# Will this change to a Trainium2 kernel pass its check?

The kernel runs 3 model parts in a row (starcoder3, gmlpb, pe) on the 8 cores of one Trainium2 chip. It is written with Tile and Bass and kept as a source tree under src/, which a build step joins into one file. The check builds it, runs it in the instruction-level simulator with the race detector on, and compares the outputs with a reference. The source before the change passes.

## The change

~~~diff
--- a/src/gmlp/enter.py
+++ b/src/gmlp/enter.py
@@ -41,7 +41,7 @@
         for j in range(3):
             c = 1536 * side + 512 * j
             i, ps = s.m["seeded"][j] if side else _seed(s, b, c, ring)
-            pe.wait(s.m["ghT"], s.m["win", b])
+            pe.wait(s.m["ghT"], s.m["win", b, side])
             for k in range(4):
                 for h in (0, 1):
                     last = pe.e.matmul(ps[64 * h : 64 * h + 64, :256], lhsT=s.ghT[:, k], rhs=s.win[b][:, k, c + 256 * h : c + 256 * h + 256], start=False, stop=k == 3)
--- a/src/gmlp/order.py
+++ b/src/gmlp/order.py
@@ -1,43 +1,45 @@
 from src.gmlp import enter, gate, plan, pos
 from src.pe import plan as eplan
 from src.star import down
-from src.star.order import fill, settle
+from src.star.order import fill
 def run(s):
     ring, big, s.down_ring = s.banks.ring(1, 2), s.banks.ring(3, 4, 0), s.banks.ring(5, 6, 7)
     x, ready = s.y0[:64, :512], list(s.m["y0", 0])
     for b in (0, 1):
         enter.norm_in(s, b, x, ready)
-        fill(s, 2)
         if b == 0:
-            down.own(s, 0, range(4, 5), s.down_ring, s.act)
+            down.send(s, 0, 4, 1)
+        fill(s, 11)
         enter.turn(s, b, ring)
         enter.seed(s, b, big)
+        fill(s, 2)
         enter.project(s, b, big)
         if b == 0:
-            win0_over = (s.pe, s.pe.n)
-            plan.load_win1(s, (2,), s.m["sv"])
+            plan.load_win1(s, 1, (0, 1), [s.m["sv"], (s.pe, s.pe.n)])
+            down.own(s, 0, range(4, 5), s.down_ring, s.act)
         else:
-            eplan.load(s, ("w_o",), s.m["sv"])
-        pos.turn(s, b, ring, s.act)
-        fill(s, 4 if b else 5)
+            down.settle(s)
+            down.send(s, 1, after=s.m["sv"])
+        fill(s, 8)
+        pos.turn(s, b, ring)
+        fill(s, 8)
         gate.mix(s, b, big)
         if b == 0:
-            plan.load_win1(s, (3,), s.m["gate"])
+            plan.load_win1(s, 1, (2, 3), [s.m["gate"]])
+            plan.load_win1(s, 0, range(4), ())
             plan.load_rest1(s)
+            down.send_rows(s, 0, [s.m["gate"]])
+        else:
+            down.send(s, 2, after=s.m["gate"])
         gate.seed(s, b, big, x, ready)
-        fill(s, 3)
+        fill(s, 15)
         out = (s.gX, s.y1)[b]
         ready = gate.leave(s, b, s.banks.ring(1, 2, 3), out)
-        if b == 0:
-            settle(s)
-            down.send_rows(s, 0)
-            s.sp.wait(win0_over, (s.pe, s.pe.n))
-            eplan.load(s, ("w_k", "w_q"), None)
         x = out
-    eplan.load(s, ("w_v",), s.m["gate"])
+    eplan.load(s, ("w_up",), [s.m["gate"]])
     gate.send(s, ready)
-    settle(s)
-    eplan.load(s, ("w_up", "w_down"), s.m["all1", 0])
+    down.settle(s)
+    eplan.load(s, ("w_down",), [s.m["all1", 0]])
     eplan.load_scale(s, s.els, "ls_a", None)
     eplan.load_scale(s, s.elm, "ls_m", None)
     s.m["block1_over"] = [(s.pe, s.pe.n), (s.dve, s.dve.n), (s.act, s.act.n)]
--- a/src/gmlp/plan.py
+++ b/src/gmlp/plan.py
@@ -2,9 +2,8 @@
 from src.common.plan import region
 from src.gmlp.config import N
 def place(s):
-    f, c, a = region(s, "F"), region(s, "C", 6144), region(s, "A")
-    s.win = [f.take("win0", [128, 4, 3072]), a.take("win1", [128, 4, 3072])]
-    s.wout = [c.take("wout0", [128, 12, 512]), a.take("wout1", [128, 12, 512])]
+    s.win = [region(s, "F").take(f"win{b}", [128, 4, 3072]) for b in (0, 1)]
+    s.wout = [region(s, "C", 6144).take("wout0", [128, 12, 512]), region(s, "E", 15360).take("wout1", [128, 12, 512])]
     d = region(s, "D")
     s.wpos_raw = d.take("wpos_raw", [128, 4, 512])
     old = region(s, "G", s.xown_byte)
@@ -22,7 +21,7 @@
     s.bin_rows, s.bout_rows = [s.rows_a, s.rows_c], [s.rows_a[96:97, :512], s.rows_a[96:97, 512:]]
 def load_first(s, after):
     st, ins = s.stream, s.ins
-    s.m["win", 0] = st.slices(s.win[0], rows(ins[N + "w_in0"]), 1, after)
+    s.m["win", 0, 0] = s.m["win", 0, 1] = st.slices(s.win[0], rows(ins[N + "w_in0"]), 1, after)
     s.m["wout", 0] = st.slices(s.wout[0], rows(ins[N + "w_out0"]), 6)
 def _rows(s, out, b):
     return [s.stream.load(out[32 * i : 32 * i + 1, :], b[i * 1024 : (i + 1) * 1024].unsqueeze(0)) for i in range(3)]
@@ -36,14 +35,13 @@
     s.m["gsbs"] = []
     for b in (0, 1):
         s.m["gsbs"] += [st.load(s.gs[b], ins[N + f"g_s{b}"].partition_broadcast(128)), st.load(s.bs[b], ins[N + f"b_s{b}"].partition_broadcast(128))]
-    load_win1(s, (0, 1), None)
-def load_win1(s, ks, after):
-    s.sp.wait(after)
-    w = rows(s.ins[N + "w_in1"])
+    s.m["wout", 1] = st.slices(s.wout[1], rows(ins[N + "w_out1"]), 6)
+def load_win1(s, side, ks, after):
+    s.sp.wait(*after)
+    w, c = rows(s.ins[N + "w_in1"]), slice(1536 * side, 1536 * side + 1536)
     for k in ks:
-        s.m.setdefault(("win", 1), []).append(s.stream.load(s.win[1][:, k : k + 1], w[:, k : k + 1]))
+        s.m.setdefault(("win", 1, side), []).append(s.stream.load(s.win[1][:, k : k + 1, c], w[:, k : k + 1, c]))
 def load_rest1(s):
     s.m["bin", 1] = _rows(s, s.rows_c, s.ins[N + "b_in1"])
     s.m["wpos", 1] = s.stream.load(s.wpos_raw, rows(s.ins[N + "w_pos1"]), s.m["pos_turned", 0])
-    s.m["wout", 1] = s.stream.slices(s.wout[1], rows(s.ins[N + "w_out1"]), 6)
 
--- a/src/gmlp/pos.py
+++ b/src/gmlp/pos.py
@@ -1,8 +1,9 @@
 from src.common.banks import half
-def turn(s, b, ring, clock):
+def turn(s, b, ring):
     pe, reads = s.pe, []
     s.m["posT", b] = []
     for p in range(4):
+        clock = (s.act, s.dve)[p % 2]
         i, ps = ring.take(pe)
         pe.wait(s.m["wpos", b], s.m["ident"])
         for r in range(4):
--- a/src/pe/mlp.py
+++ b/src/pe/mlp.py
@@ -32,7 +32,7 @@
                 last = pe.e.matmul(ps, lhsT=s.ehid[:, k, t * 128 : (t + 1) * 128], rhs=s.ew["w_down"][:, k, j * 512 : (j + 1) * 512], start=k == 0, stop=k == 3)
             done = pe.mark(last)
             clock = s.dve if t % 2 else s.act
-            clock.wait(done, *s.m["down_over"])
+            clock.wait(done, *s.m["block1_over"])
             out = s.epart[:, t, j * 512 : (j + 1) * 512]
             mark = clock.mark(clock.e.copy(out, ps) if clock is s.act else clock.e.tensor_copy(out, ps))
             ring.give(b, mark)
@@ -42,7 +42,7 @@
     dve = s.dve
     bias = (s.c["ones"][96:97, :48], s.rows_c[96:97, :], s.m["ebd"])
     b, ps, mark = fold_halves(s, s.egot, range(TILES), 512, [s.m["egot", 0], s.m["egot", 1]], ring, bias)
-    dve.wait(mark, s.m["els_m"], s.m["ex2s"], *s.m["down_over"])
+    dve.wait(mark, s.m["els_m"], s.m["ex2s"])
     for j in range(2):
         js = slice(512 * j, 512 * j + 512)
         m = dve.mark(dve.e.tensor_tensor(s.y2[:, js], ps[64 * j : 64 * j + 48, :], s.elm[:, js], ALU.mult))
--- a/src/pe/order.py
+++ b/src/pe/order.py
@@ -2,30 +2,34 @@
 from src.common.kit import ACT
 from src.pe import attend, enter, mlp, out, plan, qkv
 from src.star import down
-from src.star.order import fill, settle
+from src.star.order import fill
 def run(s):
     B = s.banks.ring
+    own = lambda j, ring=s.down_ring, clock=s.act: down.own(s, j, range(5), ring, clock)
     consts.build_late(s)
     s.preload(ACT.Exp)
     qkv.tables(s, B(1, 2))
-    fill(s, 4)
+    fill(s, 31)
+    own(1)
     enter.own_columns(s, s.pid["pool"])
     plan.store_y1(s)
+    down.send(s, 3, after=s.m["all1", 0])
     enter.normalise(s, [B(i) for i in (1, 2, 3, 4)])
-    settle(s)
-    for j in (1, 2, 3, 4):
-        down.send(s, j, after=s.m["all1", 0])
+    down.send(s, 4)
+    fill(s, 5)
     big, small = B(1, 2), B(3, 4)
-    sr, tr, mr = B(6, 7), B(3, 4), B(5)
+    sr, tr, mr = B(0, 7), B(3, 4), B(1)
     k, q = qkv.block(s, "w_k", big), qkv.block(s, "w_q", big)
     qkv.evacuate(s, "w_k", k, big, small)
     v = qkv.block(s, "w_v", big)
     qkv.evacuate(s, "w_q", q, big, small)
     qkv.evacuate(s, "w_v", v, big, small)
+    s.down_ring = B(5, 6, 2)
     for u in range(9):
         if u < 6:
             attend.scores(s, u, sr)
             attend.start(s, u, sr)
+            fill(s, 3)
         if 1 <= u < 7:
             attend.finish(s, u - 1)
         if u == 1:
@@ -37,26 +41,24 @@
     attend.send(s)
     s.preload(ACT.Gelu_apprx_tanh)
     fill(s, 99)
-    s.m["down_over"] = [(s.pe, s.pe.n)]
+    down.settle(s)
     own_ring, out_ring = B(0, 5), B(1, 2)
-    own = lambda j: down.own(s, j, range(5), own_ring, s.act)
-    own(1)
+    own(2, own_ring)
+    down.send_rows(s, 1, [s.m["emixall"]])
+    down.send(s, 5)
+    own(3, own_ring)
     out.weight_sums(s, B(4))
     for t in range(3):
         out.tile(s, t, out_ring)
     out.send_stats(s)
     out.send_x2(s, B(3))
-    own(2)
-    down.send_rows(s, 1)
-    own(3)
+    own(4, own_ring)
     out.statistics(s, [B(6), B(7)])
-    down.send(s, 5, after=s.m["eh2"])
+    down.send_rows(s, 2, [s.m["eh2"]])
     mlp.up(s, B(1, 2, 3, 4))
     out.send_residual(s)
-    own(4)
-    down.send_rows(s, 2)
+    own(5, own_ring)
+    down.send_rows(s, 3)
     mlp.down(s, B(4, 5, 6, 7))
-    own(5)
-    down.send_rows(s, 3)
     mlp.own(s, B(1, 2))
 
--- a/src/pe/plan.py
+++ b/src/pe/plan.py
@@ -1,26 +1,33 @@
 from src.common import softmax
 from src.common.clock import Ring
-from src.common.kit import F32, rows
+from src.common.kit import BF, F32, rows
 from src.common.plan import region
 from src.pe.config import N, T, D, TILES
 def place(s):
-    f, a, c, b = region(s, "F"), region(s, "A"), region(s, "C", 6144), region(s, "B")
-    s.ew = {n: f.take("e" + n, [128, k, m]) for n, k, m in (("w_k", 8, 128), ("w_q", 8, 128), ("w_v", 8, 128), ("w_o", 8, 128), ("w_up", 8, 512), ("w_down", 4, D))}
+    f, a, c, d = region(s, "F"), region(s, "A"), region(s, "C", 6144), region(s, "D")
+    s.ew = {n: a.take("e" + n, [128, k, m]) for n, k, m in (("w_k", 8, 128), ("w_q", 8, 128), ("w_v", 8, 128), ("w_o", 8, 128), ("w_up", 8, 512), ("w_down", 4, D))}
     s.all1 = c.take("all1", [128, 4, 512])
     s.emixall = c.take("emixall", [128, 8, T])
     s.els = c.take("els", [128, 128])
-    s.ehT, s.eh2, s.ex2s = a.take("ehT", [128, 8, T]), a.take("eh2", [128, 8, T]), a.take("ex2s", [48, 8, 128])
-    s.eq, s.ek, s.evT = (a.take(n, [128, T]) for n in ("eq", "ek", "evT"))
-    s.ev = a.take("ev", [128, TILES, 128])
-    s.exn = Ring([a.take(f"exn{i}", [128, 512]) for i in range(3)])
-    s.epT = Ring([a.take(f"epT{i}", [128, TILES, T]) for i in range(2)])
-    s.e_soft = softmax.rings(a, "esm", T)
-    s.emix, s.ehown = a.take("emix", [128, T]), a.take("ehown", [128, T])
-    s.ex2, s.exown = a.take("ex2", [128, TILES, 128]), a.take("exown", [128, TILES, 128])
-    s.ehid = a.take("ehid", [128, 4, T])
-    s.ehn = Ring([a.take(f"ehn{i}", [128, 128]) for i in range(2)])
+    under = lambda x, name, shape, dtype=F32: region(s, "F", x).take(name, shape, dtype)
+    at = a.at_ - a.first
+    s.etmp = Ring([region(s, "A", at + 3072 * i).take(f"etmp{i}", [128, 2, T], F32) for i in range(2)])
+    s.ehT, s.eh2 = a.take("ehT", [128, 8, T]), a.take("eh2", [128, 8, T])
+    s.erows = under(f.at_ - f.first, "erows", [2, 2, T], BF)
+    s.eq, s.ek, s.evT = (f.take(n, [128, T]) for n in ("eq", "ek", "evT"))
+    s.ev = f.take("ev", [128, TILES, 128])
+    s.espread = under(f.at_ - f.first, "espread", [128, 2, T])
+    s.exn = Ring([f.take(f"exn{i}", [128, 512]) for i in range(3)])
+    s.epT = Ring([f.take(f"epT{i}", [128, TILES, T]) for i in range(2)])
+    s.e_soft = softmax.rings(f, "esm", T)
+    s.ewide = [None, under(f.at_ - f.first, "ewide1", [128, TILES, 128], BF)]
+    s.ehown, s.emix = f.take("ehown", [128, T]), f.take("emix", [128, T])
+    s.ex2, s.exown = f.take("ex2", [128, TILES, 128]), f.take("exown", [128, TILES, 128])
+    s.ehid, s.ex2s = f.take("ehid", [128, 4, T]), f.take("ex2s", [48, 8, 128])
+    s.ehn = Ring([f.take(f"ehn{i}", [128, 128]) for i in range(2)])
+    assert f.at_ - f.first <= 24 * 1024
     s.ejunk = region(s, "F", 24 * 1024 + 1792).take("ejunk", [128, 128])
-    s.epart, s.egot, s.y2 = b.take("epart", [128, TILES, D]), b.take("egot", [128, TILES, D]), b.take("y2", [48, D])
+    s.epart, s.egot, s.y2 = d.take("epart", [128, TILES, D]), d.take("egot", [128, TILES, D]), d.take("y2", [48, D])
     s.elm = region(s, "E", 28672).take("elm", [48, D])
     s.ebo = region(s, "F", 24 * 1024 + 1536).take("ebo", [1, 128])
     s.all2 = [s.nc.dram_tensor(f"all2_{h}", [T, 512], s.y2.dtype) for h in range(2)]
@@ -30,13 +37,11 @@
     s.eraw = [g.take(f"eraw{i}", [128, TILES, 32]) for i in range(2)]
     q = region(s, "G", s.xown_byte, s.xown_byte + 4096)
     r = region(s, "G", s.xown_byte + 8192, s.q_byte)
-    s.ewide = [r.take("ewide0", [128, TILES, 128]), region(s, "A", 30592).take("ewide1", [128, TILES, 128])]
+    s.ewide[0] = r.take("ewide0", [128, TILES, 128])
     s.e_rope = [Ring([x.take(f"erope_{n}{i}", [128, T]) for i in range(2)]) for n, x in zip("sab", (q, q, r))]
     s.est, s.egot_st, s.etot = q.take("est", [128, TILES, 2], F32), q.take("egot_st", [128, 8, TILES, 2], F32), q.take("etot", [128, TILES, 2], F32)
-    s.etmp = Ring([region(s, "A", 3072 * i).take(f"etmp{i}", [128, 2, T], F32) for i in range(2)])
-    s.espread = region(s, "A", 17408).take("espread", [128, 2, T], F32)
     s.egb, s.egw, s.evals = q.take("egb", [128, 8, 2]), q.take("egw", [128, 4, 2], F32), q.take("evals", [128, TILES, 2], F32)
-    s.ehilo, s.erows = q.take("ehilo", [128, TILES, 2, 2]), region(s, "A", 14336).take("erows", [2, 2, T])
+    s.ehilo = q.take("ehilo", [128, TILES, 2, 2])
     s.esmall, s.eln = q.take("esmall", [128, 3, TILES], F32), q.take("eln", [128, TILES, 8], F32)
 def load_early(s, after):
     st, ins = s.stream, s.ins
@@ -44,7 +49,7 @@
     s.m["ebo"] = st.load(s.ebo, ins[N + "b_o"].unsqueeze(0))
     s.m["ebd"] = st.load(s.rows_c[96:97, :], ins[N + "b_down"].unsqueeze(0))
 def load(s, names, after):
-    s.sp.wait(after)
+    s.sp.wait(*after)
     for n in names:
         s.m["e", n] = s.stream.slices(s.ew[n], rows(s.ins[N + n]), 8)
 def load_scale(s, out, name, after):
--- a/src/star/down.py
+++ b/src/star/down.py
@@ -2,22 +2,22 @@
 from src.common.kit import ALU, rows
 from src.common.plan import region
 from src.star.config import N, CHUNKS, TILES, D
-GROUPS = ((0, 1), (1, 2), (3, 3))
+SLOTS = 3
 ROWS = ((0, 1), (1, 2), (3, 2), (5, 1))
 def place(s):
-    s.wd = region(s, "B").take("wd", [128, 6, D])
-    e = region(s, "E")
-    one = e.take("part1", [128, TILES, 1024])
+    b = region(s, "B")
+    s.wd = [b.take(f"wd{j}", [128, 6, 512]) for j in range(6)]
     s.bd80 = region(s, "E").take("bd80", [80, D])
-    s.part = [region(s, "E", 10240).take("part0", [128, TILES, 512]), one, e.take("part2", [128, TILES, 1536])]
+    s.part = [region(s, "E", 5120 * (j % SLOTS)).take(f"part{j}", [128, TILES, 512]) for j in range(6)]
     s.got = [region(s, "G", s.xown_byte).take("got0", [128, TILES, 512])]
-    d = region(s, "D")
-    s.got += [d.take(f"got{j}", [128, TILES, 512]) for j in range(1, 6)]
+    s.got += [region(s, "B", 6144 * (j - 1)).take(f"got{j}", [128, TILES, 512]) for j in range(1, 5)]
+    s.got += [region(s, "D", 14336).take("got5", [128, TILES, 512])]
     s.y0 = region(s, "C").take("y0", [80, D])
     s.all0 = [s.nc.dram_tensor(f"all0_{r}", [640, 512 * n], s.y0.dtype) for r, (_, n) in enumerate(ROWS)]
 def load(s, after):
     s.m["bd80"] = s.stream.load(s.bd80, s.ins[N + "b_down"].partition_broadcast(80), after)
-    s.m["wd"] = s.stream.slices(s.wd, rows(s.ins[N + "w_down"]), 1)
+    w = rows(s.ins[N + "w_down"])
+    s.m["wd"] = [s.stream.load(s.wd[j], w[:, :, 512 * j : 512 * j + 512]) for j in range(6)]
 def send_residual(s):
     s.m["x2s"] = s.exchange.scatter("x2", s.x2s, s.x2, "R (S p) i f -> S (i p) R f", [s.m["x2", t] for t in range(TILES)])
     s.m["residual_sent"] = s.exchange.read
@@ -27,33 +27,35 @@
     s.m["x2b"] = s.dve.mark(s.dve.e.tensor_tensor(x, x, s.bd80, ALU.add))
 def partial(s, j, t, ring, clock):
     pe = s.pe
-    g = next(i for i, (f, n) in enumerate(GROUPS) if f <= j < f + n)
-    at = 512 * (j - GROUPS[g][0])
     c = next(i for i, (f, n) in enumerate(CHUNKS) if f <= t < f + n)
     b, ps = ring.take(pe)
-    pe.wait(s.m["hid", c])
+    pe.wait(s.m["hid", c], s.m["wd"][j])
     for k in range(6):
-        pe.wait(s.m["wd"][k])
-        last = pe.e.matmul(ps, lhsT=s.hid[:, k, t * 128 : (t + 1) * 128], rhs=s.wd[:, k, j * 512 : (j + 1) * 512], start=k == 0, stop=k == 5)
+        if k:
+            yield
+        last = pe.e.matmul(ps, lhsT=s.hid[:, k, t * 128 : (t + 1) * 128], rhs=s.wd[j][:, k], start=k == 0, stop=k == 5)
     done = pe.mark(last)
     def empty():
-        over = (s.m["mixall_read"], s.m.get("x2b"), s.m["part_sent", 0] if g == 2 else None)
+        over = (s.m["mixall_read"], s.m.get("x2b"), s.m["part_sent", j - SLOTS] if j >= SLOTS else None)
         clock.wait(done, *over)
-        out = s.part[g][:, t, at : at + 512]
+        out = s.part[j][:, t]
         mark = clock.mark(clock.e.copy(out, ps) if clock is s.act else clock.e.tensor_copy(out, ps))
         ring.give(b, mark)
-        s.m.setdefault(("partial", g), {})[j, t] = mark
-    return empty
+        s.m["partial", j, t] = mark
+    s.unsettled = empty
+    yield
+def settle(s):
+    empty, s.unsettled = s.unsettled, None
+    if empty:
+        empty()
 def send(s, j, t0=0, n=TILES, after=None):
-    g, first = next((i, f) for i, (f, w) in enumerate(GROUPS) if f <= j < f + w)
-    at = slice(512 * (j - first), 512 * (j - first) + 512)
-    marks = [m for (jj, t), m in s.m["partial", g].items() if jj == j and t0 <= t < t0 + n]
+    marks = [s.m["partial", j, t] for t in range(t0, t0 + n)]
     if (j, t0) == (0, 0):
         marks.append(s.exchange.signal("free", [s.m["residual_sent"], *s.m["h_read"]]))
     tiles = slice(t0, t0 + n)
-    mark = s.exchange.scatter(f"dn{j}_{t0}", s.got[j][:, tiles], s.part[g][:, tiles, at], "R (S p) i f -> S (R p) i f", [*marks, after])
+    mark = s.exchange.scatter(f"dn{j}_{t0}", s.got[j][:, tiles], s.part[j][:, tiles], "R (S p) i f -> S (R p) i f", [*marks, after])
     s.m.setdefault(("got", j), []).append(mark)
-    s.m.setdefault(("part_sent", g), []).append(s.exchange.read)
+    s.m.setdefault(("part_sent", j), []).append(s.exchange.read)
 def own(s, j, tiles, ring, clock):
     js, first, rows = slice(j * 512, (j + 1) * 512), 16 * tiles[0], 16 * (tiles[-1] + 1)
     res = s.x2s.rearrange("p R f -> p (R f)")[:rows, js]
@@ -64,9 +66,9 @@
     ring.give(b, done)
     s.m["folded", j] = mark
     s.m["y0", j] = [*s.m.get(("y0", j), []), done]
-def send_rows(s, r):
+def send_rows(s, r, after=()):
     f, w = ROWS[r]
     out = s.all0[r][:, :].rearrange("(i s p) f -> s i p f", s=8, p=16)
-    ready = [m for j in range(f, f + w) for m in s.m["y0", j]]
+    ready = [*(m for j in range(f, f + w) for m in s.m["y0", j]), *after]
     s.m["all0", r] = s.exchange.to_root(f"y0_{r}", lambda rank: [(out[rank], s.y0[:, f * 512 : (f + w) * 512])], ready)
 
--- a/src/star/order.py
+++ b/src/star/order.py
@@ -16,7 +16,7 @@
     fold.build(s)
     qkv.pad_weights(s)
     s.m["half"] = s.pool.mark(s.pool.e.memset(s.half, -0.5))
-    s.turn_ring = B(5, 6, 7)
+    s.turn_ring, s.unsettled = B(5, 6, 7), None
     first.stats(s, 0)
     first.sum_on_act(s, 2)
     first.normalise(s, 0)
@@ -137,27 +137,28 @@
         up.block(s, 1, m, ring)
         if m == 4:
             for t in range(2):
-                down.partial(s, 0, t, s.down_ring, (s.dve, s.act)[t % 2])()
+                _partial(s, t)
             down.send(s, 0, 0, 2)
     up_over = [(s.pe, s.pe.n), (s.act, s.act.n)]
     for t in (2, 3):
-        down.partial(s, 0, t, s.down_ring, (s.dve, s.act)[t % 2])()
+        _partial(s, t)
     down.send(s, 0, 2, 2)
     gplan.load_second(s, up_over, s.m["got", 0])
     eplan.load_early(s, up_over)
-    s.bulk = iter([(0, 4)] + [(j, t) for j in range(1, 6) for t in range(5)])
-    fill(s, 1)
-    settle(s)
-    down.send(s, 0, 4, 1)
-    fill(s, 2)
+    eplan.load(s, ("w_k", "w_q", "w_v", "w_o"), ())
+    s.bulk = _bulk(s)
+    fill(s, 11)
     down.own(s, 0, range(4), s.down_ring, s.act)
+def _partial(s, t):
+    for _ in down.partial(s, 0, t, s.down_ring, (s.dve, s.act)[t % 2]):
+        pass
+    down.settle(s)
+def _bulk(s):
+    for j, t in [(0, 4)] + [(j, t) for j in range(1, 6) for t in range(5)]:
+        down.settle(s)
+        yield from down.partial(s, j, t, s.down_ring, s.act)
 def fill(s, n):
+    down.settle(s)
     for _ in range(n):
-        j, t = next(s.bulk, (None, None))
-        settle(s)
-        if j is None:
-            return
-        s.m["unsettled"] = down.partial(s, j, t, s.down_ring, s.act)
-def settle(s):
-    s.m.pop("unsettled", lambda: None)()
+        next(s.bulk, None)
 
~~~

## Review

The change moves many tiles between regions, splits w_down by columns, drops waits named down_over, and turns down.partial into a generator that fill steps through s.bulk. The tiles at stake lie in A, B, C, D, E, F and G. How does src/common/plan.py define the spans, and how long is each?

~~~text
$ cat -n src/common/plan.py | sed -n '1,60p'
1	from src.common.arena import Region
2	from src.common.kit import KB
3	SPANS = {
4	    "G": (0, 30),
5	    "A": (30, 66),
6	    "B": (66, 102),
7	    "C": (102, 120),
8	    "D": (120, 150),
9	    "E": (150, 180),
10	    "F": (180, 206),
11	}
12	def region(s, span, first=0, last=None):
13	    a, b = SPANS[span]
14	    return Region(s.arena, a * KB + first, a * KB + last if last else b * KB)
~~~

Spans are A 36, B 36, C 18, D 30, E 30, F 26 KB. The changed fill and bulk code stands in src/star/order.py. What does the order of the star block before and around the changed lines look like?

~~~text
$ cat -n src/star/order.py | sed -n '90,165p'
90	    for t, n in zip(s.raw_tables, ("cos", "sin")):
91	        s.m["tables_raw"] = raw.add(s.act.e.dma_start(out=t, in_=s.ins[N + n].rearrange("(p t) w -> p t w", p=128)), 16)
92	def _units(s):
93	    for u in range(18):
94	        if u < 15:
95	            attend.scores(s, u, s.score_ring)
96	            attend.start(s, u, s.score_ring)
97	        if u >= 3 and u % 3 == 2:
98	            attend.product(s, (u - 5) // 3, s.mix_ring)
99	            attend.send(s, (u - 5) // 3)
100	        if 1 <= u < 16:
101	            attend.finish(s, u - 1)
102	        if 2 <= u < 17:
103	            attend.turn(s, u - 2, s.flip_ring)
104	        yield
105	def back(s):
106	    B = s.banks.ring
107	    wo = B(0, 1)
108	    for _ in range(5):
109	        next(s.attention)
110	    for t in range(5):
111	        for third, _ in enumerate(out.tile(s, t, wo)):
112	            next(s.attention, None)
113	            if t in (2, 3) and third == 0:
114	                norm2.turn(s, t - 2, s.flip_ring)
115	        norm2.send_stats(s, t)
116	        if t:
117	            norm2.normalise(s, t - 1)
118	    s.preload(ACT.Gelu_apprx_tanh)
119	    s.m["mixall_read"] = [(s.pe, s.pe.n)]
120	    attention_over = [(s.pe, s.pe.n), (s.dve, s.dve.n), (s.act, s.act.n), (s.pool, s.pool.n), *s.m["mix_read"]]
121	    ring = B(2, 3, 4)
122	    up.block(s, 0, 0, ring)
123	    norm2.turn(s, 2, s.flip_ring)
124	    norm2.normalise(s, 4)
125	    up.block(s, 0, 1, ring)
126	    norm2.turn(s, 3, s.flip_ring)
127	    up.block(s, 0, 2, ring)
128	    norm2.turn(s, 4, s.flip_ring)
129	    down.send_residual(s)
130	    for m in range(3, 6):
131	        up.block(s, 0, m, ring)
132	    down.load(s, [s.m["h2", 4], *s.m["mixall_read"], *(s.m["acc", 1, j] for j in range(3)), s.m["vT", 1], s.m["kv_read", 1]])
133	    gplan.load_first(s, attention_over)
134	    down.add_bias(s)
135	    s.down_ring = B(5, 6, 7, 0)
136	    for m in range(6):
137	        up.block(s, 1, m, ring)
138	        if m == 4:
139	            for t in range(2):
140	                down.partial(s, 0, t, s.down_ring, (s.dve, s.act)[t % 2])()
141	            down.send(s, 0, 0, 2)
142	    up_over = [(s.pe, s.pe.n), (s.act, s.act.n)]
143	    for t in (2, 3):
144	        down.partial(s, 0, t, s.down_ring, (s.dve, s.act)[t % 2])()
145	    down.send(s, 0, 2, 2)
146	    gplan.load_second(s, up_over, s.m["got", 0])
147	    eplan.load_early(s, up_over)
148	    s.bulk = iter([(0, 4)] + [(j, t) for j in range(1, 6) for t in range(5)])
149	    fill(s, 1)
150	    settle(s)
151	    down.send(s, 0, 4, 1)
152	    fill(s, 2)
153	    down.own(s, 0, range(4), s.down_ring, s.act)
154	def fill(s, n):
155	    for _ in range(n):
156	        j, t = next(s.bulk, (None, None))
157	        settle(s)
158	        if j is None:
159	            return
160	        s.m["unsettled"] = down.partial(s, j, t, s.down_ring, s.act)
161	def settle(s):
162	    s.m.pop("unsettled", lambda: None)()
~~~

Open hazards: got1 to got4 lie over wd0 to wd3, written by other cores; win1 over win0; part slots reused; pe tiles over win1; epart over D tiles. Writes into tiles of other cores go through s.exchange. Where is it defined, and which lines call scatter, signal, to_root and gather-like methods?

~~~text
$ grep -rnE 'exchange|class Exchange' src
src/pe/mlp.py:40:        s.m["egot", j] = s.exchange.scatter(f"edn{j}", s.egot[:, :, j * 512 : (j + 1) * 512], s.epart[:, :, j * 512 : (j + 1) * 512], "R (S p) i f -> S (R p) i f", marks)
src/pe/mlp.py:52:        s.m["all2", j] = s.exchange.to_root(f"y2_{j}", lambda rank: [(out[rank], s.y2[:, js])], [mark])
src/pe/attend.py:36:    s.m["emixall"] = s.exchange.gather("emix", s.emixall, s.emix, "R p t -> S p R t", [s.m["emix", h] for h in (0, 1)])
src/pe/out.py:25:    s.m["est"] = s.exchange.gather("est", s.egot_st, s.est, "R p i t -> S p R i t", [s.m["ex2", t] for t in range(TILES)])
src/pe/out.py:27:    s.m["ex2s"] = s.exchange.scatter("ex2", s.ex2s, s.ex2, "R (S p) i f -> S (i p) R f", [s.m["ex2", t] for t in range(TILES)])
src/pe/out.py:39:    s.m["eh2"] = s.exchange.gather("eh", s.eh2, s.ehown, "R p t -> S p R t", [mark])
src/schedule.py:51:    s.pool.wait(*s.exchange.last)
src/common/state.py:4:from src.common.exchange import Exchange
src/common/state.py:17:        self.exchange = Exchange(tc, self.pool)
src/common/exchange.py:5:class Exchange:
src/gmlp/gate.py:30:    s.m["gate"] = s.exchange.scatter(f"gate{b}", s.gate, s.mixed, "R (S p) i f -> S (i p) R f", marks)
src/gmlp/gate.py:31:    s.m["mixed_free"] = [s.exchange.read]
src/gmlp/gate.py:71:        s.m["all1", first] = s.exchange.gather(f"y1_{first}", out, in_, "R (i p) f -> S (R p) i f", ready, p=16)
src/gmlp/enter.py:65:    s.m["sv"] = s.exchange.scatter(f"sv{b}", s.sv, v, "R (i p) (S f) -> S (R p) i f", [done], p=16)
src/gmlp/enter.py:66:    s.m["v_sent"] = s.exchange.read
src/star/down.py:22:    s.m["x2s"] = s.exchange.scatter("x2", s.x2s, s.x2, "R (S p) i f -> S (i p) R f", [s.m["x2", t] for t in range(TILES)])
src/star/down.py:23:    s.m["residual_sent"] = s.exchange.read
src/star/down.py:52:        marks.append(s.exchange.signal("free", [s.m["residual_sent"], *s.m["h_read"]]))
src/star/down.py:54:    mark = s.exchange.scatter(f"dn{j}_{t0}", s.got[j][:, tiles], s.part[g][:, tiles, at], "R (S p) i f -> S (R p) i f", [*marks, after])
src/star/down.py:56:    s.m.setdefault(("part_sent", g), []).append(s.exchange.read)
src/star/down.py:71:    s.m["all0", r] = s.exchange.to_root(f"y0_{r}", lambda rank: [(out[rank], s.y0[:, f * 512 : (f + w) * 512])], ready)
src/star/norm2.py:17:    s.m["stats", t] = s.exchange.gather(f"st{t}", s.norm_got[t], s.norm_st[:, t], "R p t -> S p R t", [s.m["x2", t]])
src/star/norm2.py:37:    s.m["h2", t] = s.exchange.gather(f"h{t}", s.h2[:, t], s.hown[t], "R p h t -> S p R h t", [mark])
src/star/norm2.py:38:    s.m["h_read"] = [*s.m.get("h_read", []), s.exchange.read]
src/star/attend.py:61:    s.m["mixall", t] = s.exchange.gather(f"mix{t}", s.mixall[t], s.mix[t], "R p h t -> S p R h t", [s.m["mix", t]])
src/star/attend.py:62:    s.m["mix_read"].append(s.exchange.read)
src/star/qkv.py:69:    s.m["kv_all", p] = s.exchange.to_group(f"kv{p}", parts_of, [mark])
src/star/qkv.py:70:    s.m["kv_read", p] = s.exchange.read
~~~

Sends run on s.pool. New hazard: the diff puts egot and got5 both in D, written by other cores. What orders scatter, gather, to_root and signal in src/common/exchange.py, and which counts do they wait on?

~~~text
$ cat -n src/common/exchange.py | sed -n '1,80p'
1	from concourse.replica_groups import CoreAddress, get_dma_mask_from_physical, logical_to_physical_core_id
2	from src.common.clock import Count
3	LANES = 6
4	ROOT_TOTAL = 96
5	class Exchange:
6	    def __init__(self, tc, pool):
7	        self.tc, self.pool, self.n = tc, pool, 0
8	        self.lanes = [Count(tc, f"sent{i}") for i in range(LANES)]
9	        self.last = [None] * LANES
10	    def _lane(self):
11	        i = self.n % LANES
12	        self.n += 1
13	        self.pool.wait(self.last[i])
14	        return i, self.lanes[i]
15	    def _send(self, name, out, in_, after, sizes, **form):
16	        arrived = Count(self.tc, "x_" + name)
17	        i, lane = self._lane()
18	        self.pool.wait(*after)
19	        self.pool.e.remote_dma_broadcast_einops(out, in_, arrived.sem, lane.sem, sizes=sizes or None, **form)
20	        self.last[i] = self.read = lane.expect(self.pool.e.remote_dma_broadcast_local_sem_inc)
21	        return arrived.expect(16)
22	    def signal(self, name, after=()):
23	        arrived = Count(self.tc, "x_" + name)
24	        i, lane = self._lane()
25	        self.pool.wait(*after)
26	        ins = self.pool.e.remote_sem_update_broadcast(arrived.sem, lane.sem).ins
27	        self.last[i] = lane.expect(ins.local_sem_inc())
28	        return arrived.expect(ins.remote_sem_inc())
29	    def gather(self, name, out, in_, pattern, after=(), **sizes):
30	        return self._send(name, out, in_, after, sizes, repeat=pattern)
31	    def scatter(self, name, out, in_, pattern, after=(), **sizes):
32	        return self._send(name, out, in_, after, sizes, rearrange=pattern)
33	    def to_root(self, name, parts_of, after=()):
34	        n = len(parts_of(0))
35	        return self._direct(name, lambda rank: [(0, out, in_) for out, in_ in parts_of(rank)], 16 * n, ROOT_TOTAL * n, after, True)
36	    def to_group(self, name, parts_of, after=()):
37	        near = lambda rank: [(4 * (rank // 4) + r, out, in_) for out, in_ in parts_of(rank) for r in range(4)]
38	        n = 16 * len(near(0))
39	        return self._direct(name, near, n, n, after, False)
40	    def _direct(self, name, sends_of, most, total, after, to_root):
41	        arrived = Count(self.tc, "x_" + name)
42	        i, lane = self._lane()
43	        local, arrivals = {}, [0] * 8
44	        for arm in self.pool.e.switch_core_id():
45	            for count, n in after:
46	                self.pool.e.wait_ge(count.sem, n)
47	            rank, base = arm.logical % 8, arm.logical - arm.logical % 8
48	            engines = 0
49	            for to, out, in_ in sends_of(rank):
50	                phys = logical_to_physical_core_id(base + to, arm.node_id_4)
51	                peer, mask = CoreAddress.from_physical(phys), get_dma_mask_from_physical(arm.pa.phys, phys)
52	                self.pool.e.remote_dma(out, in_, arrived.sem, lane.sem, peer.pnc, peer.rid, mask)
53	                engines += mask.bit_count()
54	                if rank not in local:
55	                    arrivals[to] += mask.bit_count()
56	            local[rank] = engines
57	            if engines < most:
58	                self.pool.e.nop().then_inc(lane.sem, most - engines)
59	            if to_root and rank:
60	                self.pool.e.nop().then_inc(arrived.sem, total)
61	        assert all(a == total or not a for a in arrivals), arrivals
62	        self.last[i] = self.read = lane.expect(most)
63	        return arrived.expect(total)
~~~

Exchange waits its lane and given marks on s.pool in order. By matmul counts of the fills, 11+11+2+8+8 ends j=1 before the gate of block 0 ends, so sv and gate of block 1 order got1 and got2. What do the gmlp gate lines read, write and wait for in src/gmlp/gate.py?

~~~text
$ cat -n src/gmlp/gate.py | sed -n '1,75p'
1	from src.common.banks import half
2	from src.common.kit import ALU, ACT
3	from src.common.vectors import col
4	from src.gmlp.config import N, P
5	def mix(s, b, ring):
6	    dve, pe, act = s.dve, s.pe, s.act
7	    full = [128, 4, 192]
8	    dve.wait(s.m["sv"], *s.m["gsbs"])
9	    dve.wait(dve.mark(dve.e.tensor_tensor(s.sv, s.sv, s.gs[b].unsqueeze(1).to_broadcast(full), ALU.mult)))
10	    ready = dve.mark(dve.e.tensor_tensor(s.sv, s.sv, s.bs[b].unsqueeze(1).to_broadcast(full), ALU.add))
11	    pe.wait(ready, *s.m["posT", b])
12	    marks = []
13	    for two in range(2):
14	        i, ps = ring.take(pe)
15	        for p in (2 * two, 2 * two + 1):
16	            o = ps[:, 192 * (p % 2) : 192 * (p % 2) + 192]
17	            for r in range(4):
18	                last = pe.e.matmul(o, lhsT=s.posT[b][:, r, p * 128 : (p + 1) * 128], rhs=s.sv[:, r], start=r == 0, stop=r == 3)
19	        done = pe.mark(last)
20	        clock = dve if two else act
21	        clock.wait(done, *s.m.get("mixed_free", []))
22	        for p in (2 * two, 2 * two + 1):
23	            o, bias = ps[:, 192 * (p % 2) : 192 * (p % 2) + 192], col(s, N + f"b_pos{b}", p)
24	            if clock is act:
25	                mark = act.mark(act.e.activation(s.mixed[:, p], o, ACT.Identity, bias=bias, scale=1.0))
26	            else:
27	                mark = dve.mark(dve.e.tensor_scalar(s.mixed[:, p], o, bias, None, ALU.add))
28	        ring.give(i, mark)
29	        marks.append(mark)
30	    s.m["gate"] = s.exchange.scatter(f"gate{b}", s.gate, s.mixed, "R (S p) i f -> S (i p) R f", marks)
31	    s.m["mixed_free"] = [s.exchange.read]
32	def seed(s, b, ring, x, ready):
33	    i, ps = s.m["out_bank"] = ring.take(s.pe)
34	    s.pe.wait(s.m["bout"], *ready)
35	    for lhsT, rhs in ((s.c["ones"][96:97, :P], s.bout_rows[b]), (s.c["ident"][:P, :P], x)):
36	        for h in (0, 1):
37	            s.pe.e.matmul(ps[64 * h : 64 * h + 64, :256], lhsT=lhsT, rhs=rhs[:, 256 * h : 256 * h + 256], start=rhs is not x, stop=False)
38	def leave(s, b, ring, out):
39	    dve, pe, act = s.dve, s.pe, s.act
40	    u, gate, thirds = s.uv[:P, :], s.gate.rearrange("p R f -> p (R f)"), []
41	    dve.wait(s.m["gate"], s.m["gelu"])
42	    for j in range(3):
43	        c = slice(512 * j, 512 * j + 512)
44	        mark = dve.mark(dve.e.tensor_tensor(u[:, c], u[:, c], gate[:, c], ALU.mult))
45	        i, ps = ring.take(pe)
46	        pe.wait(mark)
47	        for k in range(4):
48	            last = pe.e.transpose(half(ps)[:, k * 64 : (k + 1) * 64], u[:, (4 * j + k) * 128 : (4 * j + k + 1) * 128], s.c["ident"][:P, :P])
49	        done = pe.mark(last)
50	        clock = (act, act, dve)[j]
51	        clock.wait(done)
52	        dst, src = s.gpT[:, 4 * j : 4 * j + 4], half(ps)[:, :256].rearrange("p (k t) -> p k t", k=4)
53	        thirds.append(clock.mark(clock.e.copy(dst, src) if clock is act else clock.e.tensor_copy(dst, src)))
54	        ring.give(i, thirds[-1])
55	    s.m["uv_free"] = [done, s.m["v_sent"]]
56	    i, ps = s.m["out_bank"]
57	    pe.wait(s.m["wout", b])
58	    for k in range(12):
59	        pe.wait(thirds[k // 4])
60	        for h in (0, 1):
61	            last = pe.e.matmul(ps[64 * h : 64 * h + 64, :256], lhsT=s.gpT[:, k], rhs=s.wout[b][:, k, 256 * h : 256 * h + 256], start=False, stop=k == 11)
62	    done = pe.mark(last)
63	    dve.wait(done)
64	    act.wait(done)
65	    marks = [dve.mark(dve.e.tensor_copy(out[:, :256], ps[:P, :256])), act.mark(act.e.copy(out[:, 256:], ps[P:, :256]))]
66	    ring.give(i, *marks)
67	    return marks
68	def send(s, ready):
69	    for first, n in ((0, 3), (3, 1)):
70	        out, in_ = s.all1[:, first : first + n], s.y1[16 * first : 16 * (first + n)]
71	        s.m["all1", first] = s.exchange.gather(f"y1_{first}", out, in_, "R (i p) f -> S (R p) i f", ready, p=16)
~~~

The gmlp placement decides part of what lies in D, C and G. What do lines 1 to 50 of src/gmlp/plan.py place?

~~~text
$ cat -n src/gmlp/plan.py | sed -n '1,50p'
1	from src.common.kit import F32, rows
2	from src.common.plan import region
3	from src.gmlp.config import N
4	def place(s):
5	    f, c, a = region(s, "F"), region(s, "C", 6144), region(s, "A")
6	    s.win = [f.take("win0", [128, 4, 3072]), a.take("win1", [128, 4, 3072])]
7	    s.wout = [c.take("wout0", [128, 12, 512]), a.take("wout1", [128, 12, 512])]
8	    d = region(s, "D")
9	    s.wpos_raw = d.take("wpos_raw", [128, 4, 512])
10	    old = region(s, "G", s.xown_byte)
11	    s.posT = [old.take(f"posT{b}", [128, 4, 512]) for b in (0, 1)]
12	    s.gX = d.take("gX", [64, 512])
13	    s.gxn, s.ghT = d.take("gxn", [64, 512]), d.take("ghT", [128, 4, 64])
14	    s.uv = d.take("uv", [128, 1536])
15	    s.sv, s.mixed = d.take("sv", [128, 4, 192]), d.take("mixed", [128, 4, 192])
16	    s.gate, s.gpT = d.take("gate", [64, 8, 192]), d.take("gpT", [128, 12, 64])
17	    s.gs = [d.take(f"gs{b}", [128, 192]) for b in (0, 1)]
18	    s.bs = [d.take(f"bs{b}", [128, 192]) for b in (0, 1)]
19	    s.rows_a, s.rows_c = d.take("rows_a", [128, 1024]), region(s, "D", 28672).take("rows_c", [128, 1024])
20	    s.y1 = region(s, "D", 27648).take("y1", [64, 512])
21	    s.gsm = d.take("gsm", [128, 48], F32)
22	    s.bin_rows, s.bout_rows = [s.rows_a, s.rows_c], [s.rows_a[96:97, :512], s.rows_a[96:97, 512:]]
23	def load_first(s, after):
24	    st, ins = s.stream, s.ins
25	    s.m["win", 0] = st.slices(s.win[0], rows(ins[N + "w_in0"]), 1, after)
26	    s.m["wout", 0] = st.slices(s.wout[0], rows(ins[N + "w_out0"]), 6)
27	def _rows(s, out, b):
28	    return [s.stream.load(out[32 * i : 32 * i + 1, :], b[i * 1024 : (i + 1) * 1024].unsqueeze(0)) for i in range(3)]
29	def load_second(s, up_over, quiet):
30	    st, ins = s.stream, s.ins
31	    s.sp.wait(*up_over)
32	    s.m["bin", 0] = _rows(s, s.rows_a, ins[N + "b_in0"])
33	    s.sp.wait(*quiet)
34	    s.m["wpos", 0] = st.load(s.wpos_raw, rows(ins[N + "w_pos0"]))
35	    s.m["bout"] = [st.load(s.bout_rows[b], ins[N + f"b_out{b}"].unsqueeze(0)) for b in (0, 1)]
36	    s.m["gsbs"] = []
37	    for b in (0, 1):
38	        s.m["gsbs"] += [st.load(s.gs[b], ins[N + f"g_s{b}"].partition_broadcast(128)), st.load(s.bs[b], ins[N + f"b_s{b}"].partition_broadcast(128))]
39	    load_win1(s, (0, 1), None)
40	def load_win1(s, ks, after):
41	    s.sp.wait(after)
42	    w = rows(s.ins[N + "w_in1"])
43	    for k in ks:
44	        s.m.setdefault(("win", 1), []).append(s.stream.load(s.win[1][:, k : k + 1], w[:, k : k + 1]))
45	def load_rest1(s):
46	    s.m["bin", 1] = _rows(s, s.rows_c, s.ins[N + "b_in1"])
47	    s.m["wpos", 1] = s.stream.load(s.wpos_raw, rows(s.ins[N + "w_pos1"]), s.m["pos_turned", 0])
48	    s.m["wout", 1] = s.stream.slices(s.wout[1], rows(s.ins[N + "w_out1"]), 6)
~~~

The pe tiles exn and exown move to region F, over win1. Which engines write them in src/pe/enter.py, and which marks do those engines wait for?

~~~text
$ cat -n src/pe/enter.py | sed -n '1,60p'
1	from src.common import norm
2	from src.common.banks import half
3	from src.common.kit import ALU, ACT
4	from src.common.vectors import col
5	from src.pe.config import N, TILES
6	def own_columns(s, pid):
7	    from_ = s.all1[:, 0:TILES, s.ds((pid % 4) * 128, 128)]
8	    s.pool.wait(s.m["all1", 0], s.m["block1_over"])
9	    s.m["exown"] = s.pool.mark(s.pool.e.tensor_copy(s.exown, from_))
10	def normalise(s, rings):
11	    dve, pe, act = s.dve, s.pe, s.act
12	    dve.wait(s.m["all1", 0], s.m["block1_over"])
13	    for t in range(TILES):
14	        last = dve.e.bn_stats(s.eln[:, t, 0:6], s.all1[:, t])
15	    dve.wait(dve.mark(last))
16	    for t in range(TILES):
17	        last = dve.e.bn_aggr(s.eln[:, t, 6:8], s.eln[:, t, 0:6])
18	    norm.rsqrt(s, s.eln[:, :, 7], s.esmall[:, 0], s.esmall[:, 1], [dve.mark(last)])
19	    banks = [r.take(pe) for r in rings]
20	    for t in range(TILES):
21	        slot, xn = s.exn.take(dve)
22	        mark = dve.mark(dve.e.tensor_scalar(xn, s.all1[:, t], s.eln[:, t, 6:7], s.esmall[:, 0, t : t + 1], ALU.subtract, ALU.mult))
23	        pe.wait(mark)
24	        for k in range(4):
25	            last = pe.e.transpose(half(banks[k][1])[:, t * 128 : (t + 1) * 128], xn[:, k * 128 : (k + 1) * 128], s.c["ident"])
26	        done = pe.mark(last)
27	        s.exn.give(slot, done)
28	    act.wait(s.m["block1_over"])
29	    s.m["ehT"] = [None] * 8
30	    for k in range(4):
31	        e = dve if k % 2 else act
32	        e.wait(done)
33	        for kk in (k, k + 4):
34	            out, src, g, b = s.ehT[:, kk], half(banks[k][1])[:, :384], col(s, N + "g_a", kk), col(s, N + "b_a", kk)
35	            ins = act.e.activation(out, src, ACT.Identity, bias=b, scale=g) if e is act else dve.e.tensor_scalar(out, src, g, b, ALU.mult, ALU.add)
36	            s.m["ehT"][kk] = e.mark(ins)
37	        rings[k].give(banks[k][0], s.m["ehT"][k + 4])
~~~

The gmlp enter file holds turn, seed, project and the sv scatter, on which win1 loads depend. What does src/gmlp/enter.py wait for around win and sv?

~~~text
$ cat -n src/gmlp/enter.py | sed -n '1,70p'
1	from src.common import norm
2	from src.common.banks import half
3	from src.common.kit import ALU, ACT
4	from src.common.vectors import col
5	from src.gmlp.config import N, P
6	def norm_in(s, b, x, ready):
7	    dve, sm = s.dve, s.gsm
8	    dve.wait(*ready)
9	    dve.wait(dve.mark(dve.e.bn_stats(sm[:P, 0:6], x)))
10	    var = dve.mark(dve.e.bn_aggr(sm[:P, 6:8], sm[:P, 0:6]))
11	    dve.wait(norm.root(s, sm[:P, 7:8], sm[:P, 8:9], var))
12	    s.m["gxn"] = dve.mark(dve.e.tensor_scalar(s.gxn, x, sm[:P, 6:7], sm[:P, 8:9], ALU.subtract, ALU.mult))
13	def turn(s, b, ring):
14	    pe, marks = s.pe, []
15	    for clock, ks in ((s.dve, (0, 1, 2)), (s.act, (3,))):
16	        i, ps = ring.take(pe)
17	        pe.wait(s.m["gxn"])
18	        for k in ks:
19	            last = pe.e.transpose(half(ps)[:, k * 64 : (k + 1) * 64], s.gxn[:, k * 128 : (k + 1) * 128], s.c["ident"][:P, :P])
20	        done = pe.mark(last)
21	        clock.wait(done)
22	        for k in ks:
23	            out, src, g, c = s.ghT[:, k], half(ps)[:, k * 64 : (k + 1) * 64], col(s, N + f"g_a{b}", k), col(s, N + f"b_a{b}", k)
24	            ins = clock.e.activation(out, src, ACT.Identity, bias=c, scale=g) if clock is s.act else clock.e.tensor_scalar(out, src, g, c, ALU.mult, ALU.add)
25	            mark = clock.mark(ins)
26	        ring.give(i, mark)
27	        marks.append(mark)
28	    s.m["ghT"] = marks
29	def _seed(s, b, c, ring):
30	    i, ps = ring.take(s.pe)
31	    s.pe.wait(s.m["bin", b])
32	    for h in (0, 1):
33	        r, at = slice(32 * (c // 1024), 32 * (c // 1024) + 1), c % 1024 + 256 * h
34	        s.pe.e.matmul(ps[64 * h : 64 * h + 64, :256], lhsT=s.c["ones"][r, :P], rhs=s.bin_rows[b][r, at : at + 256], start=True, stop=False)
35	    return i, ps
36	def seed(s, b, ring):
37	    s.m["seeded"] = [_seed(s, b, 1536 + 512 * j, ring) for j in range(3)]
38	def project(s, b, ring):
39	    pe, act, dve, sm = s.pe, s.act, s.dve, s.gsm
40	    for side, to in ((1, slice(64, 128)), (0, slice(0, 64))):
41	        for j in range(3):
42	            c = 1536 * side + 512 * j
43	            i, ps = s.m["seeded"][j] if side else _seed(s, b, c, ring)
44	            pe.wait(s.m["ghT"], s.m["win", b])
45	            for k in range(4):
46	                for h in (0, 1):
47	                    last = pe.e.matmul(ps[64 * h : 64 * h + 64, :256], lhsT=s.ghT[:, k], rhs=s.win[b][:, k, c + 256 * h : c + 256 * h + 256], start=False, stop=k == 3)
48	            act.wait(pe.mark(last), *s.m.get("uv_free", []))
49	            for h in (0, 1):
50	                g = act.mark(act.e.activation(s.uv[to, 512 * j + 256 * h : 512 * j + 256 * h + 256], ps[64 * h : 64 * h + 64, :256], ACT.Gelu_apprx_tanh))
51	            ring.give(i, g)
52	            if side:
53	                dve.wait(g)
54	                s.m["vstats"] = dve.mark(dve.e.bn_stats(sm[64:, 12 + 6 * j : 18 + 6 * j], s.uv[64:, j * 512 : (j + 1) * 512]))
55	        if side:
56	            send_side(s, b)
57	    s.m["gelu"] = g
58	def send_side(s, b):
59	    dve, sm = s.dve, s.gsm
60	    dve.wait(s.m["vstats"])
61	    var = dve.mark(dve.e.bn_aggr(sm[64:, 6:8], sm[64:, 12:30].rearrange("p (a b) -> p a b", b=6)))
62	    dve.wait(norm.root(s, sm[64:, 7:8], sm[64:, 8:9], var))
63	    v = s.uv[64:, :]
64	    done = dve.mark(dve.e.tensor_scalar(v, v, sm[64:, 6:7], sm[64:, 8:9], ALU.subtract, ALU.mult))
65	    s.m["sv"] = s.exchange.scatter(f"sv{b}", s.sv, v, "R (i p) (S f) -> S (R p) i f", [done], p=16)
66	    s.m["v_sent"] = s.exchange.read
~~~

Sizes decide the overlaps: TILES, T and D. Where are down_over, block1_over, settle, TILES and the softmax rings named in src/?

~~~text
$ grep -rnE 'down_over|block1_over|settle|TILES =|TILES,|^T |^T,|N, T|def rings|part_sent|s\.wd\b|GROUPS|uv_free|pos_turned|"partial"' src
src/pe/config.py:2:T, D, TILES = 384, 1024, 3
src/pe/mlp.py:35:            clock.wait(done, *s.m["down_over"])
src/pe/mlp.py:45:    dve.wait(mark, s.m["els_m"], s.m["ex2s"], *s.m["down_over"])
src/pe/order.py:5:from src.star.order import fill, settle
src/pe/order.py:15:    settle(s)
src/pe/order.py:40:    s.m["down_over"] = [(s.pe, s.pe.n)]
src/pe/plan.py:5:from src.pe.config import N, T, D, TILES
src/pe/plan.py:14:    s.ev = a.take("ev", [128, TILES, 128])
src/pe/plan.py:16:    s.epT = Ring([a.take(f"epT{i}", [128, TILES, T]) for i in range(2)])
src/pe/plan.py:19:    s.ex2, s.exown = a.take("ex2", [128, TILES, 128]), a.take("exown", [128, TILES, 128])
src/pe/plan.py:23:    s.epart, s.egot, s.y2 = b.take("epart", [128, TILES, D]), b.take("egot", [128, TILES, D]), b.take("y2", [48, D])
src/pe/plan.py:30:    s.eraw = [g.take(f"eraw{i}", [128, TILES, 32]) for i in range(2)]
src/pe/plan.py:33:    s.ewide = [r.take("ewide0", [128, TILES, 128]), region(s, "A", 30592).take("ewide1", [128, TILES, 128])]
src/pe/plan.py:35:    s.est, s.egot_st, s.etot = q.take("est", [128, TILES, 2], F32), q.take("egot_st", [128, 8, TILES, 2], F32), q.take("etot", [128, TILES, 2], F32)
src/pe/plan.py:38:    s.egb, s.egw, s.evals = q.take("egb", [128, 8, 2]), q.take("egw", [128, 4, 2], F32), q.take("evals", [128, TILES, 2], F32)
src/pe/plan.py:39:    s.ehilo, s.erows = q.take("ehilo", [128, TILES, 2, 2]), region(s, "A", 14336).take("erows", [2, 2, T])
src/pe/plan.py:40:    s.esmall, s.eln = q.take("esmall", [128, 3, TILES], F32), q.take("eln", [128, TILES, 8], F32)
src/pe/enter.py:5:from src.pe.config import N, TILES
src/pe/enter.py:7:    from_ = s.all1[:, 0:TILES, s.ds((pid % 4) * 128, 128)]
src/pe/enter.py:8:    s.pool.wait(s.m["all1", 0], s.m["block1_over"])
src/pe/enter.py:12:    dve.wait(s.m["all1", 0], s.m["block1_over"])
src/pe/enter.py:28:    act.wait(s.m["block1_over"])
src/pe/attend.py:2:from src.pe.config import HEAD, T, TILES, UNITS
src/pe/attend.py:22:    s.m["epT"].append(softmax.turn(s, *s.m["ep", u], TILES, pT[:, :, t * 128 : (t + 1) * 128], ring, clock, s.e_soft))
src/pe/qkv.py:7:    s.m["etables"] = rope.tables(s, s.eraw, s.m["etab"], TILES, 32, False, s.ewide, ring, (s.ecos, s.esin))
src/pe/out.py:4:from src.pe.config import N, T, D, TILES
src/pe/out.py:57:    norm.finish(s, s.egot_st, s.etot, s.esmall, TILES, D, s.m["est"])
src/common/softmax.py:9:def rings(region, name, width):
src/gmlp/pos.py:17:    s.m["pos_turned", b] = reads
src/gmlp/order.py:4:from src.star.order import fill, settle
src/gmlp/order.py:32:            settle(s)
src/gmlp/order.py:39:    settle(s)
src/gmlp/order.py:43:    s.m["block1_over"] = [(s.pe, s.pe.n), (s.dve, s.dve.n), (s.act, s.act.n)]
src/gmlp/gate.py:55:    s.m["uv_free"] = [done, s.m["v_sent"]]
src/gmlp/plan.py:47:    s.m["wpos", 1] = s.stream.load(s.wpos_raw, rows(s.ins[N + "w_pos1"]), s.m["pos_turned", 0])
src/gmlp/enter.py:48:            act.wait(pe.mark(last), *s.m.get("uv_free", []))
src/star/down.py:4:from src.star.config import N, CHUNKS, TILES, D
src/star/down.py:5:GROUPS = ((0, 1), (1, 2), (3, 3))
src/star/down.py:8:    s.wd = region(s, "B").take("wd", [128, 6, D])
src/star/down.py:10:    one = e.take("part1", [128, TILES, 1024])
(68 lines in all)
~~~

pe/config gives T 384, D 1024, TILES 3, so epart ends at D 6144, egot at 12288, y2 at 14336, where got5 starts: no overlap. How large is softmax.rings at width 384, given the new assert of 24 KB?

~~~text
$ cat -n src/common/softmax.py | sed -n '1,50p'
1	from src.common.banks import half
2	from src.common.clock import Ring
3	from src.common.kit import F32, ALU, ACT, AX
4	class Rings:
5	    def __init__(self, region, name, width):
6	        self.e = Ring([region.take(f"{name}_e{i}", [128, width]) for i in range(3)])
7	        self.p = Ring([region.take(f"{name}_p{i}", [128, width]) for i in range(3)])
8	        self.c = Ring([region.take(f"{name}_c{i}", [128, 8], F32) for i in range(4)])
9	def rings(region, name, width):
10	    return Rings(region, name, width)
11	def start(s, b, ps, n, scored, ring, r):
12	    dve, act = s.dve, s.act
13	    ci, c = r.c.take(dve)
14	    dve.wait(scored)
15	    m = dve.mark(dve.e.tensor_reduce(c[:, 0:1], ps[:, :n], AX.X, ALU.max, negate=True))
16	    ei, e = r.e.take(act)
17	    act.wait(m)
18	    ex = act.mark(act.e.activation(e[:, :n], ps[:, :n], ACT.Exp, bias=c[:, 0:1], scale=1.0, accum_out=c[:, 1:2]))
19	    ring.give(b, ex)
20	    return ci, c, ei, e, n, ex
21	def finish(s, started, r):
22	    ci, c, ei, e, n, ex = started
23	    dve = s.dve
24	    dve.wait(ex)
25	    inv = dve.mark(dve.e.reciprocal(c[:, 2:3], c[:, 1:2]))
26	    pi, p = r.p.take(dve)
27	    dve.wait(inv)
28	    done = dve.mark(dve.e.tensor_scalar(p[:, :n], e[:, :n], c[:, 2:3], None, ALU.mult))
29	    r.e.give(ei, done)
30	    r.c.give(ci, done)
31	    return pi, p, done
32	def turn(s, pi, p, ready, nb, out, ring, clock, r):
33	    b, ps = ring.take(s.pe)
34	    s.pe.wait(ready, s.m["ident"])
35	    for k in range(nb):
36	        last = s.pe.e.transpose(half(ps)[:, k * 128 : (k + 1) * 128], p[:, k * 128 : (k + 1) * 128], s.c["ident"])
37	    done = s.pe.mark(last)
38	    r.p.give(pi, done)
39	    clock.wait(done)
40	    src = half(ps)[:, : nb * 128].rearrange("p (b t) -> p b t", t=128)
41	    ins = clock.e.copy(out, src) if clock is s.act else clock.e.tensor_copy(out, src)
42	    mark = clock.mark(ins)
43	    ring.give(b, mark)
44	    return mark
~~~

softmax.rings at 384 takes 4736 bytes, so the pe tiles taken from f end at 24192, under 24576. Which tiles does src/star/attend.py place in E, where the part tiles and wout1 now lie, and which in F?

~~~text
$ cat -n src/star/attend.py | sed -n '1,62p'
1	from src.common import softmax
2	from src.common.clock import Ring
3	from src.common.plan import region
4	from src.star.config import TILES
5	UNITS = [(t, h) for t in range(TILES) for h in range(3)]
6	def place(s):
7	    f = region(s, "F")
8	    s.soft = softmax.rings(f, "sm", 512)
9	    s.pT = Ring([f.take(f"pT{i}", [128, 4, 3, 128]) for i in range(2)])
10	    s.mix = [f.take(f"mix{t}", [128, 3, 128]) for t in range(TILES)]
11	    e = region(s, "E")
12	    s.mixall = [e.take(f"mixall{t}", [128, 8, 3, 128]) for t in range(TILES)]
13	    s.m["mix_read"] = []
14	def span(t):
15	    first = 0 if t < 4 else 1
16	    return first, t + 1 - first
17	def scores(s, u, ring):
18	    t, h = UNITS[u]
19	    r0, nb = span(t)
20	    n, pe = nb * 128, s.pe
21	    b, ps = ring.take(pe)
22	    need = [s.m["qk", p, j] for p in range(1 if t < 3 else 2) for j in (None, h)]
23	    pe.wait(*need, s.m["diag"], s.m["edge"], s.m["ident"])
24	    pe.e.matmul(ps[:, :n], lhsT=s.q[:, h, t * 128 : (t + 1) * 128], rhs=s.k[:, r0 * 128 : r0 * 128 + n], start=True, stop=False)
25	    if t >= 3:
26	        pe.e.matmul(ps[:, :128], lhsT=s.c["ident"], rhs=s.c["edge"], start=False, stop=False)
27	    last = pe.e.matmul(ps[:, n - 128 : n], lhsT=s.c["ident"], rhs=s.c["diag"], start=False, stop=True)
28	    s.m["s", u] = (b, ps, n, pe.mark(last))
29	def start(s, u, ring):
30	    b, ps, n, mark = s.m["s", u]
31	    if u == 0:
32	        for e in (s.dve, s.act):
33	            e.wait(s.m["rows_gone"])
34	    s.m["started", u] = softmax.start(s, b, ps, n, mark, ring, s.soft)
35	def finish(s, u):
36	    s.m["p", u] = softmax.finish(s, s.m["started", u], s.soft)
37	def turn(s, u, ring):
38	    t, h = UNITS[u]
39	    clock = s.act
40	    if h == 0:
41	        s.pT_now, s.m["pT"] = s.pT.open(), []
42	    i, pT, credit = s.pT_now
43	    clock.wait(*credit)
44	    nb = span(t)[1]
45	    s.m["pT"].append(softmax.turn(s, *s.m["p", u], nb, pT[:, :nb, h], ring, clock, s.soft))
46	def product(s, t, ring):
47	    r0, nb = span(t)
48	    pe = s.pe
49	    slot, pT, _ = s.pT_now
50	    b, ps = ring.take(pe)
51	    pe.wait(*s.m["pT"], *(s.m["v", r0 + k] for k in range(nb)))
52	    for k in range(nb):
53	        last = pe.e.matmul(ps[:, :384], lhsT=s.v[:, r0 + k], rhs=pT[:, k], start=k == 0, stop=k == nb - 1)
54	    done = pe.mark(last)
55	    s.pT.give(slot, done)
56	    s.dve.wait(done)
57	    mark = s.dve.mark(s.dve.e.tensor_copy(s.mix[t], ps[:, :384].rearrange("p (h t) -> p h t", h=3)))
58	    ring.give(b, mark)
59	    s.m["mix", t] = mark
60	def send(s, t):
61	    s.m["mixall", t] = s.exchange.gather(f"mix{t}", s.mixall[t], s.mix[t], "R p h t -> S p R h t", [s.m["mix", t]])
62	    s.m["mix_read"].append(s.exchange.read)
~~~

src/star/attend.py places mixall0 to mixall4 in E and the mix tiles in F, so the part tiles are guarded by mixall_read, and wout1 by up_over on s.sp. src/common/state.py was not opened. Does the check agree that the kernel passes?

## Verdict

1. The change splits wd by column block, issues partial matmuls piecewise, sends results earlier, and moves tiles.
2. The weightiest risk is remote got1 to got4 over wd0 to wd3; before, got1 to got5 lay in D, sent after all1. The fills put the last reads at matmuls 6, 36, 66, 96. The sv scatter of block 1 follows matmul 68, its gate follows 84, and all1 follows 99. The sends wait for these arrivals from all cores, so each overwrite is ordered.
3. win1 over win0: side 1 waits for sv and s.pe.n after project; side 0 follows on s.sp.
4. In D, with TILES 3, epart ends at 6144, egot at 12288, y2 at 14336, where got5 starts. The emixall wait in send_rows precedes dn5; block1_over guards epart.
5. F: 19456 + 4736 = 24192 bytes, within 24576. exn and exown wait for block1_over.
6. Part slots wait for part_sent, x2b and mixall_read. wout1, E 15360 to 27648, follows up_over.
7. Waits name earlier marks in program order, so no cycle was found. State stays unread, likely harmless.

Forecast: passes.

## The check

~~~text
tile_stack_starcoder3_gmlpb_pe.py: 39 modules, 1806 lines
Relative error of output 0 in the simulator: 5.228e-03
Relative error of output 1 in the simulator: 7.930e-03
Relative error of output 2 in the simulator: 8.590e-03
1 passed
~~~

## What the pass rests on

The check passed with three outputs under 1e-2, as forecast. The choice is between the sv and pe.n wait of load_win1, which frees win0 for win1, and the part_sent wait. Where does the library raise RaceCondition?

~~~text
$ grep -rnE 'RaceCondition|race_detect|potentially conflicting|vector_clock|happens.before' lib/concourse
(library or docs, not printed)
~~~

How do the load_win1 lines and the part_sent line stand in the changed source?

~~~text
$ grep -rnE 'load_win1|part_sent|down\.send\(' src
src/pe/order.py:16:    down.send(s, 3, after=s.m["all1", 0])
src/pe/order.py:18:    down.send(s, 4)
src/pe/order.py:48:    down.send(s, 5)
src/gmlp/order.py:11:            down.send(s, 0, 4, 1)
src/gmlp/order.py:18:            plan.load_win1(s, 1, (0, 1), [s.m["sv"], (s.pe, s.pe.n)])
src/gmlp/order.py:22:            down.send(s, 1, after=s.m["sv"])
src/gmlp/order.py:28:            plan.load_win1(s, 1, (2, 3), [s.m["gate"]])
src/gmlp/order.py:29:            plan.load_win1(s, 0, range(4), ())
src/gmlp/order.py:33:            down.send(s, 2, after=s.m["gate"])
src/gmlp/plan.py:39:def load_win1(s, side, ks, after):
src/star/down.py:39:        over = (s.m["mixall_read"], s.m.get("x2b"), s.m["part_sent", j - SLOTS] if j >= SLOTS else None)
src/star/down.py:58:    s.m.setdefault(("part_sent", j), []).append(s.exchange.read)
src/star/order.py:141:            down.send(s, 0, 0, 2)
src/star/order.py:145:    down.send(s, 0, 2, 2)
~~~

The load_win1 call with the list stands at src/gmlp/order.py 18, the part_sent tuple at src/star/down.py 39. How does race_detector.pyi describe the order between a DMA read of a source and a later engine write?

~~~text
$ cat -n lib/concourse/race_detector.pyi | sed -n '80,158p'
(library or docs, not printed)
~~~

The lines read in race_detector.pyi do not settle whether a dropped part_sent wait would show. The wait at src/gmlp/order.py line 18 is therefore taken away. Does the check then report the overwrite of win0?

win0 and win1 now share the first 24576 bytes of region F. The list at src/gmlp/order.py line 18 holds s.sp until sv of block 0 has arrived and s.pe has marked the last matmul of project(0). Without it, s.sp may issue the DMA of slices 0 and 1 of side 1 of w_in1 right after the earlier loads, with nothing ordering it after the matmuls that read those bytes of win0. The write of win1 and the reads of win0 should then race on the cores.

~~~diff
--- a/src/gmlp/order.py
+++ b/src/gmlp/order.py
@@ -15,7 +15,7 @@
         fill(s, 2)
         enter.project(s, b, big)
         if b == 0:
-            plan.load_win1(s, 1, (0, 1), [s.m["sv"], (s.pe, s.pe.n)])
+            plan.load_win1(s, 1, (0, 1), [])
             down.own(s, 0, range(4, 5), s.down_ring, s.act)
         else:
             down.settle(s)
~~~

The build should pass. The run likely stops with RaceCondition between a DMA write into win1 and a PE matmul reading win0; if the bytes land first, the read check may speak before it.

~~~text
tile_stack_starcoder3_gmlpb_pe.py: 39 modules, 1806 lines
E   concourse.bass_interp.WorkerRaceCondition: Worker process crashed during simulation: 1 (exit code 1), 2 (exit code 1), 3 (exit code 1), 4 (exit code 1), 5 (exit code 1), 6 (exit code 1), 7 (exit code 1), 8 (exit code 1)
E   Worker 1 raised bass_rust.RaceCondition: Single-core race (core 0)
E   WRITE(timed_kernel/win1_215) without proper synchronization with prior op READ(timed_kernel/win0_214) which is PE instruction #944, but this WRITE is only synchronized with PE instructions through #904. The current op is SDMA packets on HWDGE queue of SP (qSPDynamicHW) engines 0,1,2,3,4,5,6,7,8,9,10,11,12,13,14,15 (#75 on engine 0).
E   Prior Instruction I-16704 :  PE Matmult wait:S[lane2]>=64 out=[dt.float32@bank3_set:[[512, 64], [1, 256]]] in=[dt.bfloat16@timed_kernel/win0_214_set+1536:[[12288, 128], [1, 256]], dt.bfloat16@timed_kernel/ghT_223_set:[[256, 128], [1, 64]]] start_tensor_calc=False stop_tensor_calc=False tile_size=(128, 64) tile_position=(0, 0)  layer=timed_kernel
E   Current Instruction I-16796 :  SP DMACopy wait:S[lane5]>=80 out=[dt.bfloat16@timed_kernel/win1_215_set+1536:[[12288, 128], [1, 1536]]] in=[dt.bfloat16@gmlpb_w_in1_set+1536:[[3072, 128], [1, 1536]]] queue=qSPDynamicHW mode=Copy oob_is_err=True cce_op=AluOpType.bypass single_packet=False ant_dge_precooked=True  update:S[lane5]+=16 layer=timed_kernel
E   Prior READ AP: PhysicalAccessPattern(ap=[[12288, 128], [1, 256]], offset=1536, dtype=dt.bfloat16, dynamic_ap_info=None, memref='timed_kernel/win0_214', memsetref='timed_kernel/win0_214_set', shape_register=None, bass_ap=None)
E   Current WRITE AP: PhysicalAccessPattern(ap=[[12288, 128], [1, 1536]], offset=1536, dtype=dt.bfloat16, dynamic_ap_info=None, memref='timed_kernel/win1_215', memsetref='timed_kernel/win1_215_set', shape_register=None, bass_ap=None)
E   Shadow view of prior READ:740
E   Shadow view of current WRITE:11
E   Prior Instruction Traceback:
E     File "test_sim_stack_starcoder3_gmlpb_pe.py", line 1161, in test_tile_stack_starcoder3_gmlpb_pe
E       _rtest()
E     File "test_sim_stack_starcoder3_gmlpb_pe.py", line 867, in test_tile_stack_starcoder3_gmlpb_pe
E       _ret = tile_stack_starcoder3_gmlpb_pe_kernel(tc, ins, outs)
E     File "src/main.py:16, in tile_stack_starcoder3_gmlpb_pe_kernel
E       schedule__run(tc, {k: whole(v) for k, v in ins.items()}, [whole(o) for o in outs])
E     File "src/schedule.py:23, in schedule__run
E       gmlp_order__run(s)
E     File "src/gmlp/order.py:16, in gmlp_order__run
E       gmlp_enter__project(s, b, big)
E     File "src/gmlp/enter.py:47, in gmlp_enter__project
E       last = pe.e.matmul(ps[64 * h : 64 * h + 64, :256], lhsT=s.ghT[:, k], rhs=s.win[b][:, k, c + 256 * h : c + 256 * h + 256], start=False, stop=k == 3)
E   Current Instruction Traceback:
E     File "test_sim_stack_starcoder3_gmlpb_pe.py", line 1161, in test_tile_stack_starcoder3_gmlpb_pe
E       _rtest()
E     File "test_sim_stack_starcoder3_gmlpb_pe.py", line 867, in test_tile_stack_starcoder3_gmlpb_pe
E       _ret = tile_stack_starcoder3_gmlpb_pe_kernel(tc, ins, outs)
E     File "src/main.py:16, in tile_stack_starcoder3_gmlpb_pe_kernel
E       schedule__run(tc, {k: whole(v) for k, v in ins.items()}, [whole(o) for o in outs])
E     File "src/schedule.py:23, in schedule__run
E       gmlp_order__run(s)
E     File "src/gmlp/order.py:18, in gmlp_order__run
E       gmlp_plan__load_win1(s, 1, (0, 1), [])
E     File "src/gmlp/plan.py:43, in gmlp_plan__load_win1
E       s.m.setdefault(("win", 1, side), []).append(s.stream.load(s.win[1][:, k : k + 1, c], w[:, k : k + 1, c]))
E     File "src/common/stream.py:11, in load
E       mark = self.lanes[lane].add(self.sp.e.dma_start(out=out, in_=in_), 16)
E   caused by RuntimeError: in instruction I-16796: OpDebugInfo(OpDebugInfoData { op_name: None, tensorizer_id: None, filename: Some("tile_stack_starcoder3_gmlpb_pe.py"), lineno: Some(199), bass_funcname: Some("common_stream__Stream.load"), kernel_name: Some("test_tile_stack_starcoder3_gmlpb_pe:timed_kernel"), 
E   (The other workers' errors are in this exception's `raised`, and on stderr.)
1 failed
~~~

## Why

In the changed src/gmlp/plan.py, win0 and win1 are both placed at the start of region F. The first load_win1 call in src/gmlp/order.py makes s.sp wait for sv of block 0 and the s.pe mark after project(0) before loading slices 0 and 1 of side 1. With that list emptied, worker 1 raised RaceCondition: the SP write of win1 was synchronised with PE instructions through #904, while matmul #944 read win0. That patch removed both marks, so no run isolates which one suffices; nor does one isolate what protects wd0 to wd3 or the part slots.

In the source before the change and the version that passed, loads of later tiles over win0's bytes followed an s.sp wait on a PE mark taken after project(0); the run without that wait failed.

Read before the verdict: src/common/plan.py:1-60, src/star/order.py:90-165, src/common/exchange.py:1-80, src/gmlp/gate.py:1-75, src/gmlp/plan.py:1-50, src/pe/enter.py:1-60, src/gmlp/enter.py:1-70, src/common/softmax.py:1-50, src/star/attend.py:1-62.
